# Will this change to a Trainium2 kernel pass its check?

The kernel runs 3 model parts in a row (pe, gru, lumina) on the 8 cores of one Trainium2 chip. It is written with Tile and Bass and kept as a source tree under src/, which a build step joins into one file. The check builds it, runs it in the instruction-level simulator with the race detector on, and compares the outputs with a reference. The source before the change passes.

## The change

~~~diff
--- a/src/pe/layer.py
+++ b/src/pe/layer.py
@@ -26,22 +26,25 @@
     nc, sb = k.nc, k.sb
     loads = start(k)
     loads.x[TILES - 1].done(k.sp)
-    for key, out, in_ in (*load.output_weights(k), *load.up_weights(k), *load.down_weights(k)[:4]):
+    up, down = load.up_weights(k), load.down_weights(k)
+    for key, out, in_ in (*load.output_weights(k), *up[:6]):
         k.stream.push(key, out, in_)
     projected, s = first.run(k, loads)
     k.pe.after(k.act, projected.tables)
     k.cols = vectors.turn(k, loads.late, project.BANK_SPARE)
     silu = mod.condition(k, (k.pool, k.cols))
     own = []
-    def after_maxes():
+    def load_behind_projections():
         k.sp.after(k.pe, projected.last)
         k.sp.after(k.pe, projected.turns[2, 0].turned)
         k.sp.after(k.dve, projected.turns[2, 0].raw)
         k.pool.after(k.dve, projected.turns[2, 0].raw)
         k.sp.after(k.pool, k.pool.mark(nc.gpsimd.memset(sb.pe_xo[:, 1], 0.0)))
         load.own_rows(k, loads.own)
-        for key, out, in_ in lumina_load.mod_weights(k):
+        for key, out, in_ in (*lumina_load.mod_weights(k), *up[6:], *down[:4]):
             k.stream.push(key, out, in_)
+    projected.late[1] = load_behind_projections
+    def after_maxes():
         own.append(output.Own(k, loads.own, s.max_ring.read[s.max_ring.count - 1]))
         def column(j):
             k.mod = mod.columns(k, silu, (j,))
@@ -52,7 +55,7 @@
     attention.run(k, projected, s, after_maxes)
     read = mod.keep(k, k.mod)
     k.pe.after(k.dve, read)
-    for key, out, in_ in load.down_weights(k)[4:]:
+    for key, out, in_ in down[4:]:
         k.stream.push(key, out, in_, [(k.pe, k.mod)])
     h2 = output.run(k, own[0].mark, lambda count: warm(k, banks.of("warm_wo"), count))
     tables.use(k, tables.GELU)
~~~

## Review

The diff moves own-row loads and modulation weights from after_maxes into projected.late[1], and shifts part of the up and down weight pushes there. This look reads src/pe/layer.py around both hunks. What stands before and after the moved code, and which names lead to the code that calls late?

~~~text
$ cat -n src/pe/layer.py | sed -n '1,80p'
1	from src.common import banks, consts, tables, vectors
2	from src.common.lines import Batch
3	from src.common.warm import warm
4	from src.gru import layer as gru_layer
5	from src.lumina import layer as lumina_layer
6	from src.lumina import load as lumina_load
7	from src.lumina import mod
8	from src.pe import attention, first, load, mlp, output, project
9	from src.pe.config import TILES
10	class Loads:
11	    def __init__(self, k):
12	        tc = k.tc
13	        self.early, self.late, self.consts, self.qkv = (Batch(tc, n) for n in ("early", "late", "consts", "qkv"))
14	        self.angles, self.own = Batch(tc, "angles"), Batch(tc, "own")
15	        self.x = [Batch(tc, f"x{t}") for t in range(TILES)]
16	def start(k):
17	    loads = Loads(k)
18	    load.x_and_weights(k, loads.x, loads.qkv)
19	    consts.load(k, loads.consts)
20	    tables.use(k, tables.GATES)
21	    vectors.load_early(k, loads.early)
22	    load.angles(k, loads.angles)
23	    vectors.load_late(k, loads.late)
24	    return loads
25	def run(k):
26	    nc, sb = k.nc, k.sb
27	    loads = start(k)
28	    loads.x[TILES - 1].done(k.sp)
29	    for key, out, in_ in (*load.output_weights(k), *load.up_weights(k), *load.down_weights(k)[:4]):
30	        k.stream.push(key, out, in_)
31	    projected, s = first.run(k, loads)
32	    k.pe.after(k.act, projected.tables)
33	    k.cols = vectors.turn(k, loads.late, project.BANK_SPARE)
34	    silu = mod.condition(k, (k.pool, k.cols))
35	    own = []
36	    def after_maxes():
37	        k.sp.after(k.pe, projected.last)
38	        k.sp.after(k.pe, projected.turns[2, 0].turned)
39	        k.sp.after(k.dve, projected.turns[2, 0].raw)
40	        k.pool.after(k.dve, projected.turns[2, 0].raw)
41	        k.sp.after(k.pool, k.pool.mark(nc.gpsimd.memset(sb.pe_xo[:, 1], 0.0)))
42	        load.own_rows(k, loads.own)
43	        for key, out, in_ in lumina_load.mod_weights(k):
44	            k.stream.push(key, out, in_)
45	        own.append(output.Own(k, loads.own, s.max_ring.read[s.max_ring.count - 1]))
46	        def column(j):
47	            k.mod = mod.columns(k, silu, (j,))
48	        calls = [lambda j=j: column(j) for j in range(9)]
49	        for i, call in enumerate(own[0].calls()):
50	            calls.insert(2 * i, call)
51	        return calls
52	    attention.run(k, projected, s, after_maxes)
53	    read = mod.keep(k, k.mod)
54	    k.pe.after(k.dve, read)
55	    for key, out, in_ in load.down_weights(k)[4:]:
56	        k.stream.push(key, out, in_, [(k.pe, k.mod)])
57	    h2 = output.run(k, own[0].mark, lambda count: warm(k, banks.of("warm_wo"), count))
58	    tables.use(k, tables.GELU)
59	    mod.send(k, read, h2)
60	    act, x2_mark = mlp.up(k, h2)
61	    tables.use(k, tables.GATES)
62	    for line in (k.act, k.dve):
63	        k.x.departed(line, k.x.sent)
64	    gru_layer.prefetch(k, lumina_load.projection_weights(k))
65	    lumina_layer.prefetch_early(k)
66	    k.gains = mod.gains(k)
67	    entry = gru_layer.Entry(k, gru_layer.small_loads(k, [(k.pe, k.wo_done)]))
68	    angles = lumina_layer.Angles(k)
69	    return mlp.down(k, act, x2_mark, entry.chunk), entry, angles
~~~

Lines 36-51 of src/pe/layer.py show after_maxes waiting on projected.last and turns[2, 0]; line 31 calls first.run before it and line 52 hands after_maxes to attention.run, but the lines do not show who calls late. From the diff's projected.late, where in src/ are late, turns, last, raw and turned set and read?

~~~text
$ grep -rnE '\.late\b|late\[|late =|\.turns\b|projected\.|\.last\b|after_maxes|\.raw\b|\.turned\b' src
src/pe/first.py:134:        p.last = f.marks[2]
src/pe/first.py:141:    p.late = {0: queries}
src/pe/norm.py:7:        self.stats, self.roots, self.rows, self.turned, self.copied = {}, {}, {}, {}, {}
src/pe/norm.py:26:    k.dve.after(k.pe, s.turned.get(t - 4))
src/pe/norm.py:38:    s.turned[t] = k.pe.mark(inst)
src/pe/norm.py:41:    k.act.after(k.pe, s.turned[t])
src/pe/layer.py:13:        self.early, self.late, self.consts, self.qkv = (Batch(tc, n) for n in ("early", "late", "consts", "qkv"))
src/pe/layer.py:23:    vectors.load_late(k, loads.late)
src/pe/layer.py:32:    k.pe.after(k.act, projected.tables)
src/pe/layer.py:33:    k.cols = vectors.turn(k, loads.late, project.BANK_SPARE)
src/pe/layer.py:36:    def after_maxes():
src/pe/layer.py:37:        k.sp.after(k.pe, projected.last)
src/pe/layer.py:38:        k.sp.after(k.pe, projected.turns[2, 0].turned)
src/pe/layer.py:39:        k.sp.after(k.dve, projected.turns[2, 0].raw)
src/pe/layer.py:40:        k.pool.after(k.dve, projected.turns[2, 0].raw)
src/pe/layer.py:52:    attention.run(k, projected, s, after_maxes)
src/pe/mlp.py:59:        self.turned = k.pe.mark(inst)
src/pe/mlp.py:62:        k.act.after(k.pe, self.turned)
src/pe/project.py:35:        self.raw, self.angled, self.turns, self.values = {}, {}, {}, {}
src/pe/project.py:40:    k.pe.after(k.act, s.raw.get((i - 1, which)))
src/pe/project.py:45:    s.raw[i, which] = k.act.mark(nc.scalar.activation(out=sb.pe_qb[:, i % 2, which, 0:n], in_=ps, func=ACT.Identity, bias=sb.v_cqk[:, which : which + 1], scale=1.0))
src/pe/project.py:59:    cols, before = slice(t0, t0 + n), s.turns.get((i - 1, which))
src/pe/project.py:62:        k, sb.pe_qb[:, i % 2, which, 0:n], (k.act, s.raw[i, which]), sb.pe_cosT[:, cols], sb.pe_sinT[:, cols],
src/pe/project.py:63:        sb.pe_t1[:, which, 0:n], sb.pe_t2[:, which, 0:n], before.turned if before else None,
src/pe/project.py:68:    cols, dst, before = slice(t0, t0 + n), (sb.pe_qa, sb.pe_ka)[which], s.turns.get((i - 1, which))
src/pe/project.py:73:    s.turns[i, which] = rope.add(k, s.angled[i, which], bank, n, sb.pe_t1[:, which, 0:n], sb.pe_t2[:, which, 0:n], outs)
src/pe/attention.py:82:        p.turns[0, which].hold(k.pe)
src/pe/attention.py:86:def run(k, p, s, after_maxes):
src/pe/attention.py:88:        p.turns[i, 1].hold(k.pe)
src/pe/attention.py:90:        k.pe.after(k.act, p.raw[2, which])
src/pe/attention.py:103:        if i in p.late:
src/pe/attention.py:104:            p.late[i]()
src/pe/attention.py:108:                last = after_maxes()
src/gru/layer.py:22:        self.last = mark
src/gru/layer.py:24:    g, late = entry.g, output.Output(k, 2, 1, banks.of("late"))
src/gru/layer.py:32:    steps.run(k, g, entry.last, {0: start, 4: beside((angles, fold.shift)), 5: seed}, fills)
src/schedule.py:24:        g, late = gru.run(k, entry, lambda: lumina.prefetch_late(k), folded, angles.make)
src/common/rope.py:4:        self.wide, self.bank, self.turned, self.copied = wide, bank, 0, 0
src/common/rope.py:7:        k.pool.after(k.pe, self.turned)
src/common/rope.py:23:        self.turned = k.pe.mark(inst)
(42 lines in all)
~~~

The grep places the late lookup at lines 103-104 of src/pe/attention.py, after_maxes at line 108, and p.late with p.last at lines 134-141 of src/pe/first.py. From those attention lines: for which value of i does late[1] run, how far before after_maxes, and what do the surrounding engines await?

~~~text
$ cat -n src/pe/attention.py | sed -n '60,125p'
60	        s.weighed[j, h, u] = softmax.value_unit(k, sb.bank(BANKS_OUT[h])[:, 0:n], sb.pe_va[:, u, h * P : h * P + P], probs[:, u, 0:n], s.scored[job, t], u == 0, u == TILES - 1)
61	def invert(k, s, job):
62	    sb, (j, h) = k.sb, job
63	    n = CHUNKS[j][3]
64	    mine, sums = softmax.halves(h == 1)
65	    k.act.after(k.pe, s.weighed[j, h, TILES - 1])
66	    k.act.after(k.dve, s.divided.get((j - 1, h)))
67	    k.act.chain(softmax.log(k, sb.pe_ln[mine, 0:n], sb.bank(BANKS_OUT[h])[sums, 0:n]))
68	    s.inverse[job] = k.act.mark(softmax.inverse(k, sb.pe_rl[mine, 0:n], sb.pe_ln[mine, 0:n]))
69	def divide(k, s, job):
70	    sb, (j, h) = k.sb, job
71	    _, _, _, n, each, own = CHUNKS[j]
72	    mine = softmax.halves(h == 1)[0]
73	    src = sb.bank(BANKS_OUT[h])[mine, 0:n].rearrange("p (c w) -> p c w", w=each)
74	    rec = sb.pe_rl[mine, 0:n].rearrange("p (c w) -> p c w", w=each)
75	    k.dve.after(k.act, s.inverse[job])
76	    s.divided[job] = k.dve.mark(k.nc.vector.tensor_mul(sb.pe_mix[mine, :, own : own + each], src, rec))
77	    if h == 1:
78	        k.pool.after(k.dve, s.divided[job])
79	        k.x.scatter(f"mix{j}", sb.pe_mixall[:, :, own : own + each], sb.pe_mix[:, :, own : own + each])
80	def begin(k, p, n):
81	    for which in range(2):
82	        p.turns[0, which].hold(k.pe)
83	    k.pe.after(k.pool, p.blank)
84	    k.pe.after(k.act, n.copied[TILES - 1])
85	    return State(k)
86	def run(k, p, s, after_maxes):
87	    for i in (1, 2):
88	        p.turns[i, 1].hold(k.pe)
89	    for which in range(2):
90	        k.pe.after(k.act, p.raw[2, which])
91	    k.pe.after(*s.early_ring.read[s.early_ring.count - 1])
92	    tables.use(k, tables.ATTENTION)
93	    maxes = s.maxes
94	    units = [unit for job in JOBS for unit in units_of(job)]
95	    later, last = {}, []
96	    for call in p.beside:
97	        maxes.pop(0)()
98	        call()
99	    beside = len(maxes)
100	    for i in range(len(units) + 2 + LATER[-1]):
101	        if i < len(units):
102	            score(k, s, *units[i])
103	        if i in p.late:
104	            p.late[i]()
105	        while maxes and len(maxes) > beside - (i + 1) * beside / (len(units) - SPARE):
106	            maxes.pop(0)()
107	            if not maxes:
108	                last = after_maxes()
109	        if last:
110	            last.pop(0)()
111	        if 2 <= i < len(units) + 2:
112	            job, t, tiles = units[i - 2]
113	            k.pe.after(k.dve, p.values[2])
114	            value(k, s, job, t, tiles)
115	            if t + tiles == TILES:
116	                later[i + LATER[0]] = lambda job=job: invert(k, s, job)
117	                later[i + LATER[1]] = lambda job=job: divide(k, s, job)
118	        if i in later:
119	            later[i]()
120	    return s
~~~

The grep places p.last and p.late at lines 134 and 141 of src/pe/first.py; it printed the two assignments but not the code around them. From those lines: when is projected.last marked, which turns exist by then, and what does the query entry late[0] issue before late[1] would run?

~~~text
$ cat -n src/pe/first.py | sed -n '84,143p'
84	    f.table(0)
85	    f.stats(7)
86	    f.spread(1, 0, 1)
87	    f.scale(6)
88	    f.turn(6)
89	    f.value_product(0, 0, 1)
90	    f.stats(8)
91	    f.spread(1, 2, 3)
92	    f.scale(7)
93	    f.turn(7)
94	    f.value_product(0, 2, 3)
95	    f.angled(0, 1)
96	    f.angled(0, 0)
97	    f.stats(9)
98	    f.scale(8)
99	    f.summed(0, 1)
100	    f.summed(0, 0, k.dve)
101	    f.table(1)
102	    f.spread(2, 0, 1, 2, 3)
103	    f.blank(8, 9)
104	    f.ready(1)
105	    f.product(1, 1)
106	    f.turn(8)
107	    f.scale(9)
108	    f.turn(9)
109	    f.angled(1, 1)
110	    f.product(1, 0)
111	    s = attention.begin(k, f.p, f.n)
112	    s.early(k, 2)
113	    f.summed(1, 1)
114	    f.table(2)
115	    f.ready(2)
116	    f.product(2, 1)
117	    f.angled(1, 0)
118	    s.early(k, 2)
119	    f.values(0)
120	    f.summed(1, 0)
121	    f.product(2, 0)
122	    f.angled(2, 1)
123	    s.early(k, 1)
124	    f.summed(2, 1)
125	    s.early(k, 1)
126	    f.value_product(1, 0, 1)
127	    s.early(k, 2)
128	    f.value_product(1, 2, 3)
129	    f.values(1)
130	    p = f.p
131	    k.norms, p.tables = f.n, f.tables[2]
132	    def value_product():
133	        f.value_product(2, 0, 1)
134	        p.last = f.marks[2]
135	    def queries():
136	        f.angled(2, 0)
137	        k.pe.after(k.pool, k.cols)
138	        f.summed(2, 0, bank=project.BANK_SPARE)
139	    none = lambda: None
140	    p.beside = (none, none, none, value_product, none, lambda: f.values(2))
141	    p.late = {0: queries}
142	    return p, s
~~~

In src/pe/attention.py line 104 runs late[1] at i=1, after queries at i=0; value_product sets p.last in the loop at line 96. Open hazards: bytes under pe_xo and the moved weight tiles, stream counts, and sp order. Where are pe_xo, own_rows, mod_weights, up_weights, down_weights and stream.push defined or used?

~~~text
$ grep -rnE 'pe_xo\b|own_rows|mod_weights|up_weights|down_weights|output_weights|stream\b|class Stream|pe_up\w*|pe_wd\w*|pe_wu\w*|m_w\w*' src
src/main.py:6:from src.common.stream import Stream
src/main.py:18:        self.stream, self.x = Stream(tc, self.sp), Exchange(tc, nc)
src/pe/output.py:17:            nc.tensor.transpose(ps[:, c % 4, 0:P], sb.pe_xo[:, 0, c * P : (c + 1) * P], sb.k_ident[:, :])
src/pe/output.py:18:            inst = nc.tensor.transpose(ps[:, c % 4, P:OWN], sb.pe_xo[:, 1, c * P : (c + 1) * P], sb.k_ident[:, 0:32])
src/pe/output.py:30:        k.stream.wait(k.pe, f"w_o{i}")
src/pe/layer.py:29:    for key, out, in_ in (*load.output_weights(k), *load.up_weights(k), *load.down_weights(k)[:4]):
src/pe/layer.py:30:        k.stream.push(key, out, in_)
src/pe/layer.py:41:        k.sp.after(k.pool, k.pool.mark(nc.gpsimd.memset(sb.pe_xo[:, 1], 0.0)))
src/pe/layer.py:42:        load.own_rows(k, loads.own)
src/pe/layer.py:43:        for key, out, in_ in lumina_load.mod_weights(k):
src/pe/layer.py:44:            k.stream.push(key, out, in_)
src/pe/layer.py:55:    for key, out, in_ in load.down_weights(k)[4:]:
src/pe/layer.py:56:        k.stream.push(key, out, in_, [(k.pe, k.mod)])
src/pe/layer.py:57:    h2 = output.run(k, own[0].mark, lambda count: warm(k, banks.of("warm_wo"), count))
src/pe/mlp.py:15:            k.stream.wait(k.pe, f"w_up{j // 4}")
src/pe/mlp.py:38:                    k.stream.wait(k.pe, f"w_dn{j // 4}")
src/pe/plan.py:34:    ("pe_xo", A0 + 44544, (P, 2, 1024), BF, "att", "att"),
src/pe/load.py:14:def own_rows(k, batch):
src/pe/load.py:18:    batch.load(nc.sync, sb.pe_xo[:, 0], mine[0:1, 0:8].squeeze(0))
src/pe/load.py:19:    batch.load(nc.sync, sb.pe_xo[0:32, 1], mine[0:1, 8:10].squeeze(0))
src/pe/load.py:20:def output_weights(k):
src/pe/load.py:23:def up_weights(k):
src/pe/load.py:26:def down_weights(k):
src/gru/output.py:18:            k.stream.wait(k.pe, f"g_w_o{i}")
src/gru/layer.py:7:    for items, mark in ((load.input_weights(k), up[0]), (load.recurrent_weights(k), up[3]), (between, up[7]), (load.output_weights(k), up[7])):
src/gru/layer.py:9:            k.stream.push(key, out, in_, [(k.pe, mark), (k.dve, k.x2_moved)])
src/gru/steps.py:38:        k.stream.wait(k.pe, f"g_w_back{i}")
src/gru/steps.py:66:        k.stream.wait(k.pe, f"g_w_in{i}")
src/gru/load.py:9:def output_weights(k):
src/schedule.py:48:        warm(k, banks.of("warm_wo2"), 3)
src/schedule.py:56:        warm(k, banks.of("warm_wo2"), 12)
src/common/banks.py:18:    ("warm_wo", (3,), "wo", "wo", ("wo",)),
src/common/banks.py:46:    ("warm_wo2", (5,), "l_wo", "l_wo", ()),
src/common/stream.py:2:class Stream:
src/lumina/output.py:6:BANKS, BANKS_SUM, BANKS_NORM, BANK_SPARE = (banks.of(n) for n in ("part", "sum", "l_norm", "warm_wo2"))
src/lumina/output.py:13:        k.stream.wait(k.pe, f"l_w_o{i}")
src/lumina/layer.py:3:    for key, out, in_ in load.output_weights(k):
src/lumina/layer.py:4:        k.stream.push(key, out, in_, [(k.pe, k.up_done[7])])
src/lumina/layer.py:7:        k.stream.pieces(key, pieces, [(k.pe, k.down_done)], 3)
src/lumina/mlp.py:11:        k.stream.wait(k.pe, key)
(45 lines in all)
~~~

The grep places pe_xo at src/pe/plan.py line 34, A0 plus 44544, tagged att; Stream at src/common/stream.py line 2; own_rows, up_weights and down_weights at lines 14-26 of src/pe/load.py. From the plan lines: which tiles share bytes with pe_xo, and over which phases do they live?

~~~text
$ cat -n src/pe/plan.py | sed -n '1,60p'
1	from src.common.names import BF, F32, P
2	W_QKV, W_O, W_UP, W_DN, A0 = 4096, 10240, 26624, 92160, 157696
3	X_TILES = W_DN + 45056
4	DN_HEAD = 16
5	ROWS = (
6	    ("w_qkv", W_QKV, (P, 3, 8, P), BF, "start", "qkv"),
7	    ("w_o", W_O, (P, 8, 1024), BF, "start", "wo"),
8	    ("w_up", W_UP, (P, 8, 8, 512), BF, "start", "up"),
9	    ("w_dn", W_DN, (P, DN_HEAD, 1024), BF, "start", "down"),
10	    ("w_dn_tail", W_DN + DN_HEAD * 2048, (P, 32 - DN_HEAD, 1024), BF, "up", "down"),
11	    ("pe_x", X_TILES, (P, 10, 1024), BF, "start", "qkv"),
12	    ("pe_hT", A0, (P, 8, 1280), BF, "start", "qkv"),
13	    ("pe_hn", W_DN + 32768, (P, 4, 1024), BF, "start", "qkv"),
14	    ("pe_qb", A0 + 20736, (P, 2, 2, 512), BF, "start", "qkv"),
15	    ("pe_t1", A0 + 26624, (P, 2, 512), BF, "start", "qkv"),
16	    ("pe_t2", W_DN + 40960, (P, 2, 512), BF, "start", "qkv"),
17	    ("pe_cvb", A0 + 28672, (P, P), F32, "start", "qkv"),
18	    ("pe_qa", A0 + 29184, (P, 2, 1280), BF, "start", "att"),
19	    ("pe_ka", A0 + 34304, (P, 2, 1280), BF, "start", "att"),
20	    ("pe_va", A0 + 39424, (P, 10, 256), BF, "start", "att"),
21	    ("pe_cosT", A0 + 44544, (P, 1280), BF, "start", "qkv"),
22	    ("pe_sinT", A0 + 47104, (P, 1280), BF, "start", "qkv"),
23	    ("pe_mixall", A0 + 49664, (P, 8, 160), BF, "start", "wo"),
24	    ("v_bqkv", A0 + 53504, (1, 3, P), BF, "start", "qkv"),
25	    ("pe_angn", A0 + 52224, (P, 2, 10, 32), BF, "start", "qkv"),
26	    ("pe_angx", W_DN + 43008, (P, 8, 2, 32, 2), BF, "start", "qkv"),
27	    ("pe_PT0", A0, (P, 10, 512), BF, "att", "att"),
28	    ("pe_PT1", A0 + 10240, (P, 10, 512), BF, "att", "att"),
29	    ("pe_m2", A0 + 20480, (P, 2, 4, 2), F32, "att", "att"),
30	    ("pe_m1", A0 + 20608, (P, 2, 4), BF, "att", "att"),
31	    ("pe_ln", A0 + 20672, (P, 512), F32, "att", "att"),
32	    ("pe_rl", A0 + 22720, (P, 512), F32, "att", "att"),
33	    ("pe_mix", A0 + 24768, (P, 8, 160), BF, "att", "wo"),
34	    ("pe_xo", A0 + 44544, (P, 2, 1024), BF, "att", "att"),
35	    ("pe_x2e", W_QKV, (P, 8, 160), F32, "att", "up"),
36	    ("pe_x2", A0, (P, 8, 160), F32, "up", "down"),
37	    ("pe_x2b", A0 + 5120, (P, 8, 160), BF, "wo", "wo"),
38	    ("pe_c", A0 + 7680, (P, 8, 128), F32, "wo", "wo"),
39	    ("pe_cb", A0 + 11776, (P, 8, 32), F32, "wo", "wo"),
40	    ("pe_sq", A0 + 12800, (P, 8, 160), BF, "wo", "wo"),
41	    ("pe_h2", A0 + 15360, (P, 8, 160), BF, "wo", "up"),
42	    ("pe_rstd", A0 + 17920, (P, 2, 160), F32, "wo", "wo"),
43	    ("pe_hid", A0 + 29184, (P, 32, 160), BF, "up", "down"),
44	    ("pe_y0", A0 + 19200, (P, 8, 160), BF, "down", "l_att"),
45	    ("pe_y0n", A0 + 21760, (P, 2, 1024), BF, "down", "l_qkv"),
46	)
~~~

The earlier grep placed class Stream at line 2 of src/common/stream.py, with pushes from src/pe/layer.py and waits at src/pe/mlp.py lines 15 and 38. From these lines: how does a push choose its semaphore and count, and could a changed push order make two increments reach one wait?

~~~text
$ cat -n src/common/stream.py | sed -n '1,50p'
1	LANES = 6
2	class Stream:
3	    def __init__(self, tc, sp):
4	        self.sp = sp
5	        self.sems = [tc.alloc_semaphore(f"stream_{i}") for i in range(LANES)]
6	        self.count = 0
7	        self.at = {}
8	    def push(self, key, out, in_, free=(), most=LANES):
9	        i, lane = self.count, self.count % LANES
10	        if i >= most:
11	            self.arrived(self.sp, i - most)
12	        for line, mark in free:
13	            self.sp.after(line, mark)
14	        self.sp.e.dma_start(out=out, in_=in_).then_inc(self.sems[lane], 16)
15	        self.at[key] = i
16	        self.count += 1
17	    def pieces(self, key, parts, free=(), most=LANES):
18	        for i, (out, in_) in enumerate(parts):
19	            self.push((key, i), out, in_, free, most)
20	        self.at[key] = self.count - 1, len(parts)
21	    def wait(self, line, key):
22	        last, count = self.at[key] if isinstance(self.at[key], tuple) else (self.at[key], 1)
23	        for i in range(max(last - count + 1, last - LANES + 1), last + 1):
24	            self.arrived(line, i)
25	    def arrived(self, line, i):
26	        lane, value = i % LANES, 16 * (i // LANES + 1)
27	        name = f"stream_{lane}"
28	        if line.seen.get(name, 0) < value:
29	            line.e.wait_ge(self.sems[lane], value)
30	            line.seen[name] = value
~~~

The grep placed own_rows at line 14, output_weights at line 20, up_weights at line 23 and down_weights at line 26 of src/pe/load.py. From these lines: how many items does each return, under which keys, and into which tiles, so that up[6:] and down[:4] can be named?

~~~text
$ cat -n src/pe/load.py | sed -n '1,40p'
1	from concourse import bass
2	from src.pe.config import TILES
3	from src.pe.plan import DN_HEAD
4	def x_and_weights(k, tiles, weights):
5	    names = iter(enumerate(("pe_w_q", "pe_w_k", "pe_w_v")))
6	    for t in range(TILES):
7	        tiles[t].load(k.nc.sync, k.sb.pe_x[:, t], k.ins["pe_x"][t * 128 : (t + 1) * 128, :])
8	        if t in (1, 2, 3):
9	            i, name = next(names)
10	            weights.load(k.nc.sync, k.sb.w_qkv[:, i], k.ins[name][:, :].rearrange("(p k) n -> p k n", k=8))
11	def angles(k, batch):
12	    for i, name in enumerate(("pe_cos", "pe_sin")):
13	        batch.load(k.nc.sync, k.sb.pe_angn[:, i], k.ins[name][:, :].rearrange("(t p) d -> p t d", p=128))
14	def own_rows(k, batch):
15	    nc, sb = k.nc, k.sb
16	    x = k.ins["pe_x"][:, :].rearrange("(i c b) d -> c i b d", c=8, b=16)
17	    mine = x[bass.ds(k.pid, 1)]
18	    batch.load(nc.sync, sb.pe_xo[:, 0], mine[0:1, 0:8].squeeze(0))
19	    batch.load(nc.sync, sb.pe_xo[0:32, 1], mine[0:1, 8:10].squeeze(0))
20	def output_weights(k):
21	    src = k.ins["pe_w_o"][:, :].rearrange("(k p) n -> p k n", p=128)
22	    return [(f"w_o{i}", k.sb.w_o[:, 4 * i : 4 * i + 4], src[:, 4 * i : 4 * i + 4]) for i in range(2)]
23	def up_weights(k):
24	    src = k.ins["pe_w_up"][:, :].rearrange("(k p) (g n) -> p g k n", p=128, n=512)
25	    return [(f"w_up{g}", k.sb.w_up[:, g], src[:, g]) for g in range(8)]
26	def down_weights(k):
27	    src = k.ins["pe_w_down"][:, :].rearrange("(j p) n -> p j n", p=128)
28	    head = DN_HEAD // 4
29	    out = [(f"w_dn{g}", k.sb.w_dn[:, 4 * g : 4 * g + 4], src[:, 4 * g : 4 * g + 4]) for g in range(head)]
30	    for g in range(head, 8):
31	        at = 4 * g - DN_HEAD
32	        out.append((f"w_dn{g}", k.sb.w_dn_tail[:, at : at + 4], src[:, 4 * g : 4 * g + 4]))
33	    return out
~~~

Lines 8-16 of src/common/stream.py make push i await arrival i-6 before reusing its lane, and load.py lines 23-30 put up[6:] and down[:4] in w_up and w_dn. plan.py puts pe_xo over pe_cosT and pe_sinT. From mod_weights in the diff: into which tile does it load, who reads it, and who uses cos, sin, angx, hn, t2 and pe_x?

~~~text
$ grep -rnE 'W_DN|X_TILES|W_UP|def mod_weights|w_mod|mod_w|sb\.(pe_x|pe_cosT|pe_sinT|pe_angx|pe_hn|pe_t2|w_dn|w_up)\b' src
src/main.py:30:        "lumina_w_mod": by_column, "lumina_b_mod": (EIGHT,),
src/pe/first.py:15:        self.angles, self.fold, self.marks, self.tables = rope.Tables(k.sb.pe_angx, project.BANK_SPARE), project.Fold(), {}, {}
src/pe/first.py:46:        jobs = [(sb.pe_angn[:, a, c[0] : c[0] + c[1]], by_block(out, c)) for a, out in enumerate((sb.pe_cosT, sb.pe_sinT))]
src/pe/norm.py:10:    x = sb.pe_x[:, t]
src/pe/norm.py:28:        nc.vector.tensor_scalar(out=sb.pe_hn[:, t % 4], in0=sb.pe_x[:, t], scalar1=sb.v_mv[:, slot, 0:1], scalar2=sb.v_rs[:, slot : slot + 1], op0=ALU.subtract, op1=ALU.mult)
src/pe/norm.py:37:        inst = nc.tensor.transpose(ps[:, c], sb.pe_hn[:, t % 4, c:1024:KC], sb.k_ident[:, :])
src/pe/layer.py:43:        for key, out, in_ in lumina_load.mod_weights(k):
src/pe/mlp.py:18:            inst = nc.tensor.matmul(ps, lhsT=sb.w_up[:, j // 4, c, (j % 4) * P : (j % 4 + 1) * P], rhs=sb.pe_h2[:, c], start=(c == 0), stop=(c == KC - 1))
src/pe/mlp.py:39:            w = sb.w_dn[:, j] if j < DN_HEAD else sb.w_dn_tail[:, j - DN_HEAD]
src/pe/project.py:62:        k, sb.pe_qb[:, i % 2, which, 0:n], (k.act, s.raw[i, which]), sb.pe_cosT[:, cols], sb.pe_sinT[:, cols],
src/pe/project.py:63:        sb.pe_t1[:, which, 0:n], sb.pe_t2[:, which, 0:n], before.turned if before else None,
src/pe/project.py:73:    s.turns[i, which] = rope.add(k, s.angled[i, which], bank, n, sb.pe_t1[:, which, 0:n], sb.pe_t2[:, which, 0:n], outs)
src/pe/plan.py:2:W_QKV, W_O, W_UP, W_DN, A0 = 4096, 10240, 26624, 92160, 157696
src/pe/plan.py:3:X_TILES = W_DN + 45056
src/pe/plan.py:8:    ("w_up", W_UP, (P, 8, 8, 512), BF, "start", "up"),
src/pe/plan.py:9:    ("w_dn", W_DN, (P, DN_HEAD, 1024), BF, "start", "down"),
src/pe/plan.py:10:    ("w_dn_tail", W_DN + DN_HEAD * 2048, (P, 32 - DN_HEAD, 1024), BF, "up", "down"),
src/pe/plan.py:11:    ("pe_x", X_TILES, (P, 10, 1024), BF, "start", "qkv"),
src/pe/plan.py:13:    ("pe_hn", W_DN + 32768, (P, 4, 1024), BF, "start", "qkv"),
src/pe/plan.py:16:    ("pe_t2", W_DN + 40960, (P, 2, 512), BF, "start", "qkv"),
src/pe/plan.py:26:    ("pe_angx", W_DN + 43008, (P, 8, 2, 32, 2), BF, "start", "qkv"),
src/pe/load.py:7:        tiles[t].load(k.nc.sync, k.sb.pe_x[:, t], k.ins["pe_x"][t * 128 : (t + 1) * 128, :])
src/pe/load.py:25:    return [(f"w_up{g}", k.sb.w_up[:, g], src[:, g]) for g in range(8)]
src/pe/load.py:29:    out = [(f"w_dn{g}", k.sb.w_dn[:, 4 * g : 4 * g + 4], src[:, 4 * g : 4 * g + 4]) for g in range(head)]
src/gru/plan.py:2:from src.pe.plan import A0, W_DN
src/gru/plan.py:23:    ("g_y1", W_DN + 16384, (P, 2, 768), BF, "gru", "l_wo"),
src/lumina/plan.py:2:from src.pe.plan import A0, W_DN
src/lumina/plan.py:9:    ("l_w_mod", W_DN + 32768, (P, 12, 1152), BF, "att", "wo"),
src/lumina/plan.py:46:    ("l_qa", W_DN + 19456, (P, 3, 256), BF, "gru", "l_att"),
src/lumina/plan.py:47:    ("l_ka", W_DN + 20992, (P, 3, 256), BF, "gru", "l_att"),
src/lumina/plan.py:48:    ("l_va", W_DN + 22528, (P, 2, 3, 128), BF, "gru", "l_att"),
src/lumina/mod.py:23:        inst = nc.tensor.matmul(sb.bank(BANK)[:, j : j + 1], lhsT=sb.l_w_mod[:, c, j * P : (j + 1) * P], rhs=sb.l_silu[:, c : c + 1], start=(c == 0), stop=(c == KC - 1))
src/lumina/load.py:11:def mod_weights(k):
src/lumina/load.py:12:    src = rows(k, "lumina_w_mod")
src/lumina/load.py:13:    return [(f"l_mod{i}", k.sb.l_w_mod[:, 4 * i : 4 * i + 4], src[:, 4 * i : 4 * i + 4]) for i in range(3)]
~~~

mod_weights fills l_w_mod at W_DN+32768, 27648 bytes from 12x1152x2, across pe_hn, pe_t2, pe_angx and part of pe_x; mod.py line 23 reads it on PE. Readers of t2, cos and sin pass through src/common/rope.py. From rope.py: on which engines are they read, and what do raw and turned mark?

~~~text
$ cat -n src/common/rope.py | sed -n '1,75p'
1	from src.common.names import P
2	class Tables:
3	    def __init__(self, wide, bank):
4	        self.wide, self.bank, self.turned, self.copied = wide, bank, 0, 0
5	    def spread(self, k, jobs, parts=range(4)):
6	        nc, copies = k.nc, [(i, h) for i in range(len(jobs)) for h in range(2)]
7	        k.pool.after(k.pe, self.turned)
8	        for i, h in (copies[part] for part in parts):
9	            angles = jobs[i][0]
10	            n = angles.shape[1]
11	            src = angles.unsqueeze(3).broadcast_to([P, n, 32, 2])
12	            spread = k.pool.mark(nc.gpsimd.tensor_copy(self.wide[:, 4 * i : 4 * i + n, h], src))
13	        return lambda: self.turn(k, jobs, spread)
14	    def turn(self, k, jobs, spread):
15	        nc, sb = k.nc, k.sb
16	        k.pe.after(k.pool, spread)
17	        k.pe.after(k.act, self.copied)
18	        ps = sb.bank_bf(self.bank)
19	        for i, (angles, _) in enumerate(jobs):
20	            for t in range(angles.shape[1]):
21	                src = self.wide[:, 4 * i + t].rearrange("p h i two -> p (h i two)")
22	                inst = nc.tensor.transpose(ps[:, (4 * i + t) * P : (4 * i + t + 1) * P], src, sb.k_ident[:, :])
23	        self.turned = k.pe.mark(inst)
24	        k.act.after(k.pe, self.turned)
25	        for i, (angles, out) in enumerate(jobs):
26	            cols = ps[:, 4 * i * P : (4 * i + angles.shape[1]) * P]
27	            self.copied = k.act.mark(nc.scalar.copy(out, cols.rearrange("p (t c b) -> p t c b", c=8, b=16)))
28	        return self.copied
29	class Turn:
30	    def __init__(self, raw, turned, read):
31	        self.raw, self.turned, self.read = raw, turned, read
32	    def hold(self, line):
33	        for pair in self.read:
34	            line.after(*pair)
35	def products(k, raw, raw_mark, cos, sin, t1, t2, free):
36	    k.dve.after(*raw_mark)
37	    k.dve.after(k.pe, free)
38	    k.nc.vector.tensor_mul(t1, raw, cos)
39	    return k.dve.mark(k.nc.vector.tensor_mul(t2, raw, sin))
40	def add(k, mark, bank, n, t1, t2, outs):
41	    nc, sb = k.nc, k.sb
42	    ps = sb.bank(bank)[:, 0:n]
43	    k.pe.after(k.dve, mark)
44	    nc.tensor.matmul(ps, lhsT=sb.k_ident[:, :], rhs=t1, start=True, stop=False)
45	    turned = k.pe.mark(nc.tensor.matmul(ps, lhsT=sb.k_turn[:, :], rhs=t2, start=False, stop=True))
46	    read = []
47	    for rows, dst, line in outs:
48	        line.after(k.pe, turned)
49	        read.append((line, line.mark((nc.scalar.copy if line is k.act else nc.vector.tensor_copy)(dst, ps[rows]))))
50	    return Turn(mark, turned, read)
~~~

rope.py bears on which engines read pe_t2, cos and sin; project.py lines 59-73 call rope with these tiles. From project.py: what do angled, add and the values step wait on, and do any of them still read pe_t2, pe_cosT or pe_sinT after the marks that late[1] waits on?

~~~text
$ cat -n src/pe/project.py | sed -n '30,105p'
30	    for c in range(KC):
31	        inst = nc.vector.tensor_scalar_mul(sb.w_qkv[:, :, c], sb.w_qkv[:, :, c], sb.v_gaf[:, c : c + 1])
32	    f.scaled = k.dve.mark(inst)
33	class Chunks:
34	    def __init__(self):
35	        self.raw, self.angled, self.turns, self.values = {}, {}, {}, {}
36	def product(k, s, i, chunk, which):
37	    nc, sb = k.nc, k.sb
38	    _, _, t0, n, _, _ = chunk
39	    ps = sb.bank((BANK_Q, BANK_K)[which])[:, 0:n]
40	    k.pe.after(k.act, s.raw.get((i - 1, which)))
41	    for c in range(KC):
42	        inst = nc.tensor.matmul(ps, lhsT=sb.w_qkv[:, which, c], rhs=sb.pe_hT[:, c, t0 : t0 + n], start=(c == 0), stop=(c == KC - 1))
43	    k.act.after(k.pe, k.pe.mark(inst))
44	    k.act.after(k.dve, s.angled.get((i - 2, which)))
45	    s.raw[i, which] = k.act.mark(nc.scalar.activation(out=sb.pe_qb[:, i % 2, which, 0:n], in_=ps, func=ACT.Identity, bias=sb.v_cqk[:, which : which + 1], scale=1.0))
46	def value_product(k, s, i, chunk, tiles):
47	    nc, sb = k.nc, k.sb
48	    _, _, t0, n, _, _ = chunk
49	    ps = sb.bank(BANK_V)[:, 0:n]
50	    k.pe.after(k.dve, s.values.get(i - 1))
51	    for t in tiles:
52	        for c in range(KC):
53	            at = t0 + t * P
54	            inst = nc.tensor.matmul(ps[:, t * P : (t + 1) * P], lhsT=sb.pe_hT[:, c, at : at + P], rhs=sb.w_qkv[:, 2, c], start=(c == 0), stop=(c == KC - 1))
55	    return k.pe.mark(inst)
56	def angled(k, s, i, chunk, tables, which):
57	    sb = k.sb
58	    _, _, t0, n, _, _ = chunk
59	    cols, before = slice(t0, t0 + n), s.turns.get((i - 1, which))
60	    k.dve.after(k.act, tables)
61	    s.angled[i, which] = rope.products(
62	        k, sb.pe_qb[:, i % 2, which, 0:n], (k.act, s.raw[i, which]), sb.pe_cosT[:, cols], sb.pe_sinT[:, cols],
63	        sb.pe_t1[:, which, 0:n], sb.pe_t2[:, which, 0:n], before.turned if before else None,
64	    )
65	def summed(k, s, i, chunk, which, line, bank=None):
66	    sb = k.sb
67	    _, _, t0, n, _, _ = chunk
68	    cols, dst, before = slice(t0, t0 + n), (sb.pe_qa, sb.pe_ka)[which], s.turns.get((i - 1, which))
69	    if before:
70	        before.hold(k.pe)
71	    outs = [(slice(0, 64), dst[0:64, 0, cols], line), (slice(64, 128), dst[0:64, 1, cols], line)]
72	    bank = BANKS_TURN[which] if bank is None else bank
73	    s.turns[i, which] = rope.add(k, s.angled[i, which], bank, n, sb.pe_t1[:, which, 0:n], sb.pe_t2[:, which, 0:n], outs)
74	def values(k, s, i, chunk, mark, bias):
75	    nc, sb = k.nc, k.sb
76	    _, _, t0, n, _, _ = chunk
77	    ps = sb.bank(BANK_V)[:, 0:n].rearrange("p (t f) -> p t f", f=P)
78	    a, tiles = t0 // P, n // P
79	    k.dve.after(k.pe, mark)
80	    k.dve.after(k.act, bias)
81	    for h, at in ((0, 0), (1, 192)):
82	        add = sb.pe_cvb[:, 64 * h : 64 * h + 64].unsqueeze(1).broadcast_to([P, tiles, 64])
83	        inst = nc.vector.tensor_tensor(out=sb.pe_va[:, a : a + tiles, at : at + 64], in0=ps[:, :, 64 * h : 64 * h + 64], in1=add, op=ALU.add)
84	    s.values[i] = k.dve.mark(inst)
~~~

The earlier grep showed pe_angx passed to rope.Tables at line 15 of src/pe/first.py and pe_angn, pe_cosT and pe_sinT used at line 46. From lines 10-82: which engines write the tables and read pe_x and pe_hn, what is marks[2], and do these precede the marks awaited in late[1]?

~~~text
$ cat -n src/pe/first.py | sed -n '8,83p'
8	    cols = slice(640 * j, 640 * j + 640)
9	    part, value = ((sb.pe_qa[64:128, h, cols], 0.0), (sb.pe_ka[64:128, h, cols], 1.0), (sb.pe_va[:, 5 * h : 5 * h + 5, 64:192], 1.0))[i // 4]
10	    k.pool.after(k.pool, k.pool.n)
11	    return k.pool.chain(k.nc.gpsimd.memset(part, value))
12	class First:
13	    def __init__(self, k, loads):
14	        self.k, self.loads, self.n, self.p = k, loads, norm.Norm(), project.Chunks()
15	        self.angles, self.fold, self.marks, self.tables = rope.Tables(k.sb.pe_angx, project.BANK_SPARE), project.Fold(), {}, {}
16	    def stats(self, *tiles):
17	        for t in tiles:
18	            norm.stats(self.k, self.n, t, self.loads.x[t])
19	            norm.rows(self.k, self.n, t)
20	            if t <= 5:
21	                self.blank(t + 2)
22	    def blank(self, *parts):
23	        for i in parts:
24	            self.p.blank = blank(self.k, i)
25	    def scale(self, t):
26	        norm.scale(self.k, self.n, t)
27	    def turn(self, t):
28	        norm.turn(self.k, self.n, t, banks.of("tile"), project.BANK_SPARE, IDLE.get(t, 0))
29	    def bias(self):
30	        project.fold_bias(self.k, self.fold, self.loads.qkv, self.loads.early)
31	    def gain(self):
32	        project.fold_gain(self.k, self.fold, self.loads.early)
33	    def ready(self, i):
34	        self.k.pe.after(self.k.act, self.fold.bias)
35	        self.k.pe.after(self.k.act, self.n.copied[min(4 * i + 3, TILES - 1)])
36	        self.k.pe.after(self.k.dve, self.fold.scaled)
37	    def product(self, i, which):
38	        project.product(self.k, self.p, i, CHUNKS[i], which)
39	    def value_product(self, i, *tiles):
40	        self.marks[i] = project.value_product(self.k, self.p, i, CHUNKS[i], tiles)
41	    def values(self, i):
42	        project.values(self.k, self.p, i, CHUNKS[i], self.marks[i], self.fold.bias)
43	    def spread(self, i, *parts):
44	        sb, c = self.k.sb, CHUNKS[i]
45	        self.loads.angles.done(self.k.pool)
46	        jobs = [(sb.pe_angn[:, a, c[0] : c[0] + c[1]], by_block(out, c)) for a, out in enumerate((sb.pe_cosT, sb.pe_sinT))]
47	        self.make = self.angles.spread(self.k, jobs, parts)
48	    def table(self, i):
49	        self.tables[i] = self.make()
50	    def angled(self, i, which):
51	        project.angled(self.k, self.p, i, CHUNKS[i], self.tables[i], which)
52	    def summed(self, i, which, line=None, bank=None):
53	        project.summed(self.k, self.p, i, CHUNKS[i], which, line or self.k.act, bank)
54	def run(k, loads):
55	    f = First(k, loads)
56	    loads.consts.done(k.pe)
57	    f.blank(0, 1)
58	    f.stats(0, 1)
59	    f.scale(0)
60	    f.turn(0)
61	    f.stats(2)
62	    f.scale(1)
63	    f.turn(1)
64	    f.stats(3)
65	    f.bias()
66	    f.scale(2)
67	    f.turn(2)
68	    f.stats(4)
69	    f.scale(3)
70	    f.gain()
71	    f.turn(3)
72	    f.scale(4)
73	    f.stats(5)
74	    f.spread(0, 0, 1)
75	    f.stats(6)
76	    f.spread(0, 2, 3)
77	    warm(k, project.BANK_SPARE, 3)
78	    f.ready(0)
79	    f.product(0, 1)
80	    f.turn(4)
81	    f.product(0, 0)
82	    f.scale(5)
83	    f.turn(5)
~~~

rope.py lines 35-50 and project.py show DVE reading cos and sin and writing t2, with PE reading t2; raw and turned mark those steps. rope.py lines 5-28 show Pool spreading the angles into the wide tile (pe_angx, first.py line 15), PE turning it and ACT writing the tables named at first.py line 46; marks[2] is value_product's PE mark, and its tile 8-9 work precedes it. norm.stats' engine for pe_x stayed unread. Does the changed kernel pass the check?

## Verdict

1. The change runs the own-row loads and mod_weights at i=1 of attention.run, before after_maxes, and queues w_up6, w_up7 and w_dn0-3 behind them.
2. Marks: value_product sets projected.last in the loop at attention.py 96; queries sets turns[2, 0] at i=0 (first.py 132-141). late[1] keeps the same four waits and the memset, so both marks exist.
3. Memory, the main risk: pe_xo lies over pe_cosT and pe_sinT. l_w_mod covers W_DN+32768 to W_DN+60416 (12*1152*2 = 27648), over pe_hn, pe_t2, pe_angx and part of pe_x (plan.py 11-26). angled(2, 0) is the last products step, and its DVE mark is raw; turned covers the PE read of t2 (rope.py 35-50). PE waited for ACT's projected.tables at layer.py 32, and the awaited Pool memset follows the spreads.
4. Not opened: the engine that reads pe_x in norm.stats. DVE, PE and Pool are waited for directly, ACT through PE, so this likely closes.
5. w_dn's head ends at W_DN+32768 (16*2048), below l_w_mod; w_up lies below W_DN.
6. Stream: push i waits for i-6 on its lane, and keys record the new index (stream.py 8-30), so a lane's increments stay ordered. The tail pushes still start at 17.
7. Deadlock: sp waits on marks emitted earlier; mod weights stand ahead of the delayed weights. Result: likely passes.

Forecast: passes.

## The check

~~~text
tile_stack_pe_gru_lumina.py: 47 modules, 2146 lines
Relative error of output 0 in the simulator: 2.944e-03
Relative error of output 1 in the simulator: 4.073e-03
Relative error of output 2 in the simulator: 4.556e-03
1 passed
~~~

## What the pass rests on

The run passed with relative errors of 2.944e-03, 4.073e-03 and 4.556e-03, so yes to the last question. The sp wait on turns[2, 0].turned appears decisive for pe_t2, which l_w_mod covers. src/pe/layer.py line 2 imports src/common/lines.py. How do after, mark and seen work there, and could a wait on another engine already imply this one?

~~~text
$ cat -n src/common/lines.py | sed -n '1,60p'
1	class Line:
2	    def __init__(self, tc, engine, name):
3	        self.e, self.name = engine, name
4	        self.sem = tc.alloc_semaphore(f"line_{name}")
5	        self.n = 0
6	        self.seen = {}
7	    def mark(self, inst):
8	        inst.then_inc(self.sem, 1)
9	        self.n += 1
10	        return self.n
11	    def chain(self, inst):
12	        value = self.mark(inst)
13	        self.after(self, value)
14	        return value
15	    def after(self, line, value):
16	        if value and self.seen.get(line.name, 0) < value:
17	            self.e.wait_ge(line.sem, value)
18	            self.seen[line.name] = value
19	class Batch:
20	    def __init__(self, tc, name):
21	        self.name, self.sem, self.n = name, tc.alloc_semaphore(f"batch_{name}"), 0
22	    def load(self, engine, out, in_):
23	        engine.dma_start(out=out, in_=in_).then_inc(self.sem, 16)
24	        self.n += 16
25	        return self
26	    def done(self, line):
27	        if line.seen.get(self.name, 0) < self.n:
28	            line.e.wait_ge(self.sem, self.n)
29	            line.seen[self.name] = self.n
~~~

lines.py 7-18 answers it: marks count up per engine and a wait covers earlier marks, so last does not imply the later turned mark, and raw precedes the PE read of t2. The lines read show no other path from that read to sp. Without the sp wait on turned, does the check see the l_mod loads collide with the PE read of pe_t2?

In src/pe/layer.py, k.sp.after(k.pe, projected.turns[2, 0].turned) holds the modulation loads until PE has read pe_t2 in the second matmul of rope.add. pe_t2 starts at W_DN+40960 and l_w_mod covers W_DN+32768 to W_DN+60416. projected.last is an earlier PE mark and raw says that DVE has written t2, not that PE has read it. Without this wait, nothing in the lines read orders the l_mod loads after that matmul, so the race detector should likely report a race on these bytes.

~~~diff
--- a/src/pe/layer.py
+++ b/src/pe/layer.py
@@ -36,7 +36,6 @@
     own = []
     def load_behind_projections():
         k.sp.after(k.pe, projected.last)
-        k.sp.after(k.pe, projected.turns[2, 0].turned)
         k.sp.after(k.dve, projected.turns[2, 0].raw)
         k.pool.after(k.dve, projected.turns[2, 0].raw)
         k.sp.after(k.pool, k.pool.mark(nc.gpsimd.memset(sb.pe_xo[:, 1], 0.0)))
~~~

The build succeeds; the run stops with a RaceCondition between the DMA write of l_w_mod and the PE matmul reading pe_t2 in rope.add. No deadlock and no semaphore race is expected.

~~~text
tile_stack_pe_gru_lumina.py: 47 modules, 2145 lines
E   concourse.bass_interp.WorkerRaceCondition: Worker process crashed during simulation: 1 (exit code 1), 2 (exit code 1), 3 (exit code 1), 4 (exit code 1), 5 (exit code 1), 6 (exit code 1), 7 (exit code 1), 8 (exit code 1)
E   Worker 1 raised bass_rust.RaceCondition: Single-core race (core 0)
E   WRITE(timed_kernel/l_w_mod_178) without proper synchronization with prior op READ(timed_kernel/pe_t2_127) which is PE instruction #313, but this WRITE is only synchronized with PE instructions through #310. The current op is SDMA packets on HWDGE queue of SP (qSPDynamicHW) engines 0,1,2,3,4,5,6,7,8,9,10,11,12,13,14,15 (#40 on engine 0).
E   Prior Instruction I-962 :  PE Matmult out=[dt.float32@psum_banks_set+3584:[[4096, 128], [1, 256]]] in=[dt.bfloat16@timed_kernel/pe_t2_127_set:[[1024, 128], [1, 256]], dt.bfloat16@timed_kernel/k_mats_101_set+128:[[512, 128], [1, 128]]] start_tensor_calc=False stop_tensor_calc=True tile_size=(128, 128) tile_position=(0, 0)  update:S[line_pe]++1 layer=timed_kernel
E   Current Instruction I-981 :  SP DMACopy wait:S[stream_2]>=16 out=[dt.bfloat16@timed_kernel/l_w_mod_178_set:[[13824, 128], [1152, 4], [1, 1152]]] in=[dt.bfloat16@lumina_w_mod_set:[[1152, 128], [147456, 4], [1, 1152]]] queue=qSPDynamicHW mode=Copy oob_is_err=True cce_op=AluOpType.bypass single_packet=False ant_dge_precooked=True  update:S[stream_2]+=16 layer=timed_kernel
E   Prior READ AP: PhysicalAccessPattern(ap=[[1024, 128], [1, 256]], offset=0, dtype=dt.bfloat16, dynamic_ap_info=None, memref='timed_kernel/pe_t2_127', memsetref='timed_kernel/pe_t2_127_set', shape_register=None, bass_ap=None)
E   Current WRITE AP: PhysicalAccessPattern(ap=[[13824, 128], [1152, 4], [1, 1152]], offset=0, dtype=dt.bfloat16, dynamic_ap_info=None, memref='timed_kernel/l_w_mod_178', memsetref='timed_kernel/l_w_mod_178_set', shape_register=None, bass_ap=None)
E   Shadow view of prior READ:505
E   Shadow view of current WRITE:552
E   Prior Instruction Traceback:
E     File "test_sim_stack_pe_gru_lumina.py", line 1161, in test_tile_stack_pe_gru_lumina
E       _rtest()
E     File "test_sim_stack_pe_gru_lumina.py", line 867, in test_tile_stack_pe_gru_lumina
E       _ret = tile_stack_pe_gru_lumina_kernel(tc, ins, outs)
E     File "src/main.py:36, in tile_stack_pe_gru_lumina_kernel
E       schedule__run(k)
E     File "src/schedule.py:15, in schedule__run
E       schedule__stages(k)
E     File "src/schedule.py:21, in schedule__stages
E       y, entry, angles = pe_layer__run(k)
E     File "src/pe/layer.py:54, in pe_layer__run
E       pe_attention__run(k, projected, s, after_maxes)
E     File "src/pe/attention.py:104, in pe_attention__run
E       p.late[i]()
E     File "src/pe/first.py:138, in queries
E       f.summed(2, 0, bank=pe_project__BANK_SPARE)
E     File "src/pe/first.py:53, in summed
E       pe_project__summed(self.k, self.p, i, pe_config__CHUNKS[i], which, line or self.k.act, bank)
E     File "src/pe/project.py:73, in pe_project__summed
E       s.turns[i, which] = common_rope__add(k, s.angled[i, which], bank, n, sb.pe_t1[:, which, 0:n], sb.pe_t2[:, which, 0:n], outs)
E     File "src/common/rope.py:45, in common_rope__add
E       turned = k.pe.mark(nc.tensor.matmul(ps, lhsT=sb.k_turn[:, :], rhs=t2, start=False, stop=True))
E   Current Instruction Traceback:
E     File "test_sim_stack_pe_gru_lumina.py", line 1161, in test_tile_stack_pe_gru_lumina
E       _rtest()
E     File "test_sim_stack_pe_gru_lumina.py", line 867, in test_tile_stack_pe_gru_lumina
E       _ret = tile_stack_pe_gru_lumina_kernel(tc, ins, outs)
E     File "src/main.py:36, in tile_stack_pe_gru_lumina_kernel
E       schedule__run(k)
E     File "src/schedule.py:15, in schedule__run
...
E     File "src/common/stream.py:14, in push
E       self.sp.e.dma_start(out=out, in_=in_).then_inc(self.sems[lane], 16)
E   caused by RuntimeError: in instruction I-981: OpDebugInfo(OpDebugInfoData { op_name: None, tensorizer_id: None, filename: Some("tile_stack_pe_gru_lumina.py"), lineno: Some(119), bass_funcname: Some("common_stream__Stream.push"), kernel_name: Some("test_tile_stack_pe_gru_lumina:timed_kernel"), 
E   (The other workers' errors are in this exception's `raised`, and on stderr.)
1 failed
~~~

## Why

In src/pe/layer.py the modulation loads into l_w_mod are now issued at i=1 of attention.run, and they overlay pe_t2, which starts at W_DN+40960 inside l_w_mod's range from W_DN+32768. The queries entry at i=0 issues the PE matmul in src/common/rope.py that reads pe_t2 and whose mark is turns[2, 0].turned; sp waits on that mark before the loads. With that one wait removed, the run failed with RaceCondition: the l_w_mod write was synchronized with PE only through instruction #310, while the pe_t2 read was #313. With it, the check passed. The runs do not isolate the other waits, the pe_xo overlay or the stream order.

In the versions shown, the l_w_mod loads held where sp waited for the turned mark of the last pe_t2 read, and raced where the waits on projected.last and raw remained without it.

Read before the verdict: src/pe/layer.py:1-80, src/pe/attention.py:60-125, src/pe/first.py:84-143, src/pe/plan.py:1-60, src/common/stream.py:1-50, src/pe/load.py:1-40, src/common/rope.py:1-75, src/pe/project.py:30-105, src/pe/first.py:8-83.
